# Will this change to a Trainium2 kernel pass its check?

The kernel runs 3 model parts in a row (f5, fnetb, gmlpl) on the 8 cores of one Trainium2 chip. It is written with Tile and Bass and kept as a source tree under src/, which a build step joins into one file. The check builds it, runs it in the instruction-level simulator with the race detector on, and compares the outputs with a reference. The source before the change passes.

## The change

~~~diff
--- a/src/f5/config.py
+++ b/src/f5/config.py
@@ -5,6 +5,6 @@
 EPS = 1e-6
 SCALE = 0.125
 PER_CORE = D // CORES
-WARM_MOD, WARM_ROPE, WARM_MIX, WARM_NORM, WARM_END = 60, 14, 30, 16, 12
+WARM_MOD, WARM_ROPE, WARM_MIX, WARM_NORM, WARM_END = 80, 14, 30, 16, 12
 WARM_TOP = 3
 
--- a/src/f5/front.py
+++ b/src/f5/front.py
@@ -13,25 +13,24 @@
     norms.append(first.tile(1))
     first.scale(0, norms[0])
     spread = rope.spread(nc, s, b)
+    norms.append(first.tile(2))
     first.scale(1, norms[1])
-    norms.append(first.tile(2))
-    first.scale(2, norms[2])
-    norms.append(first.tile(3))
-    first.scale(3, norms[3])
     free = rope.turn(nc, arena, s, b, consts, spread)
     cols.turn(nc, s, arena.bank16(2, cols.n), consts)
+    outs = [arena.bank(bank, 6, at=384) for bank in (0, 1)]
+    s.wait(nc.tensor, silu)
+    halves = [modulate.product(nc, s, b, outs[0], 0)]
+    norms.append(first.tile(3))
+    for a in (2, 3, 4):
+        first.scale(a, norms[a])
+        norms += [first.tile(a + 2)] if a < 4 else []
     first.turn(0, {2: cols.ready, 6: free[0], 7: free[1]})
     for a in (1, 2, 3):
         first.turn(a)
-    outs = [arena.bank(bank, 6, at=384) for bank in (6, 7)]
-    s.wait(nc.tensor, silu)
-    halves = [modulate.product(nc, s, b, outs[0], 0)]
-    norms += [first.tile(4), first.tile(5)]
-    first.scale(4, norms[4])
     halves.append(modulate.product(nc, s, b, outs[1], 1))
     own = modulate.own(nc, s, b, outs, halves, early.col("b_mod", 0, 6))
     first.scale(5, norms[5])
-    first.turn(4, {6: own, 7: own})
+    first.turn(4, {0: own})
     first.turn(5)
     consts.fill_rest(nc, s)
     s.keep(*b.w_mod.all(), b.silu[:, :], b.silu16[:, :], *b.x.all(), b.stats[:, :, :, :], b.mv[:, :, :], b.rstd[:, :, :], b.nbias[:, :, :],
~~~

## Review

The change moves the first modulate.product call ahead of the turns and the outs of both calls from banks 6 and 7 to banks 0 and 1. What does the whole of src/f5/front.py do before and after the changed lines, and which waits does it name?

~~~text
$ cat -n src/f5/front.py | sed -n '1,80p'
1	from concourse import mybir
2	from src.f5 import modulate, rope
3	from src.f5.config import KT
4	from src.f5.ln1 import FirstNorm
5	ALU = mybir.AluOpType
6	def run(nc, arena, s, b, consts, early, cols):
7	    consts.fill(nc, s)
8	    early.turn(nc, s, arena.bank16(0, early.n), consts, consts.ready)
9	    s.wait(nc.gpsimd, consts.filled)
10	    first = FirstNorm(nc, arena, s, b, consts)
11	    norms = [first.tile(0)]
12	    silu = modulate.silu_cond(nc, s, b, early)
13	    norms.append(first.tile(1))
14	    first.scale(0, norms[0])
15	    spread = rope.spread(nc, s, b)
16	    first.scale(1, norms[1])
17	    norms.append(first.tile(2))
18	    first.scale(2, norms[2])
19	    norms.append(first.tile(3))
20	    first.scale(3, norms[3])
21	    free = rope.turn(nc, arena, s, b, consts, spread)
22	    cols.turn(nc, s, arena.bank16(2, cols.n), consts)
23	    first.turn(0, {2: cols.ready, 6: free[0], 7: free[1]})
24	    for a in (1, 2, 3):
25	        first.turn(a)
26	    outs = [arena.bank(bank, 6, at=384) for bank in (6, 7)]
27	    s.wait(nc.tensor, silu)
28	    halves = [modulate.product(nc, s, b, outs[0], 0)]
29	    norms += [first.tile(4), first.tile(5)]
30	    first.scale(4, norms[4])
31	    halves.append(modulate.product(nc, s, b, outs[1], 1))
32	    own = modulate.own(nc, s, b, outs, halves, early.col("b_mod", 0, 6))
33	    first.scale(5, norms[5])
34	    first.turn(4, {6: own, 7: own})
35	    first.turn(5)
36	    consts.fill_rest(nc, s)
37	    s.keep(*b.w_mod.all(), b.silu[:, :], b.silu16[:, :], *b.x.all(), b.stats[:, :, :, :], b.mv[:, :, :], b.rstd[:, :, :], b.nbias[:, :, :],
38	           b.cs[:, :, :, :], b.cos2[:, :, :], b.sin2[:, :, :], by="pe act dve pool")
39	    s.keep(*arena.banks(*range(8)), by="pe act dve")
~~~

The front file and the diff show product half 0 moving ahead of first.turn(0) to (3), product half 1 staying between turns 3 and 4, and the outs of both moving to banks 0 and 1 at offset 384, while first.turn(4) now waits on own for bank 0 alone. Which banks, tiles and waits does FirstNorm use in tile, scale and turn?

~~~text
$ cat -n src/f5/ln1.py | sed -n '1,80p'
1	from src.common.norm import Norm
2	from src.f5.config import EPS, KD, KT
3	BY_DVE = (5,)
4	class FirstNorm:
5	    def __init__(self, nc, arena, s, b, consts):
6	        self.nc, self.arena, self.s, self.b, self.consts = nc, arena, s, b, consts
7	        self.ready = [None] * KT
8	    def tile(self, a):
9	        nc, s, b = self.nc, self.s, self.b
10	        norm = Norm(nc, s, EPS, b.stats[:, a, :, :], b.mv[:, a, :], b.rstd[:, a, :], self.consts.minus_half[:, :])
11	        for j in range(2):
12	            norm.part(j, b.x[a][:, j * 512 : (j + 1) * 512])
13	        norm.finish()
14	        return norm
15	    def scale(self, a, norm):
16	        b = self.b
17	        if a in BY_DVE:
18	            self.ready[a] = norm.by_dve(b.x[a], b.x[a])
19	        else:
20	            norm.bias(b.nbias[:, a, :])
21	            self.ready[a] = norm.by_act(b.x[a], b.x[a], b.nbias[:, a, :])
22	    def turn(self, a, free={}):
23	        nc, s, b = self.nc, self.s, self.b
24	        s.wait(nc.tensor, self.ready[a])
25	        for k in range(KD):
26	            s.wait(nc.tensor, free.get(k))
27	            out = self.arena.bank16(k, 128, at=a * 128)
28	            last = nc.tensor.transpose(out, b.x[a][:, k * 128 : (k + 1) * 128], self.consts.eye)
29	        return s.up("pe", last)
~~~

The front file showed calls of modulate.silu_cond, product and own, of which the diff moves only product half 0, with halves and outs handed to own. Which engines do they run on, what do they wait for, and what do they return as semaphores or counts?

~~~text
$ cat -n src/f5/modulate.py | sed -n '1,80p'
1	from concourse import mybir
2	from src.f5.config import KD
3	ALU, ACTF = mybir.AluOpType, mybir.ActivationFunctionType
4	def silu_cond(nc, s, b, cols):
5	    cond = cols.col("cond", 0, KD)
6	    s.wait(nc.scalar, cols.ready)
7	    s.wait(nc.vector, s.up("act", nc.scalar.activation(b.silu[:, :], cond, ACTF.Tanh, scale=0.5)))
8	    s.wait(nc.vector, s.up("dve", nc.vector.tensor_scalar(b.silu[:, :], b.silu[:, :], 1.0, 0.5, ALU.add, ALU.mult)))
9	    return s.up("dve", nc.vector.tensor_tensor(b.silu16[:, :], b.silu[:, :], cond, ALU.mult))
10	def product(nc, s, b, out, half):
11	    first = half * KD // 2
12	    for j in range(6):
13	        for k in range(first, first + KD // 2):
14	            last = nc.tensor.matmul(out[:, j : j + 1], b.w_mod[k][:, j * 128 : (j + 1) * 128], b.silu16[:, k : k + 1], start=k == first, stop=k == first + KD // 2 - 1)
15	    return s.up("pe", last)
16	def own(nc, s, b, outs, marks, bias):
17	    s.wait(nc.vector, marks[0])
18	    s.wait(nc.vector, s.up("dve", nc.vector.tensor_tensor(b.mod_own[:, :], outs[0], bias, ALU.add)))
19	    s.wait(nc.vector, marks[1])
20	    return s.up("dve", nc.vector.tensor_tensor(b.mod_own[:, :], outs[1], b.mod_own[:, :], ALU.add), b.mod_own[:, :])
21	def flat(b):
22	    return b.mod[:, :, :].rearrange("p r c -> p (r c)")
23	def one_plus(nc, s, b):
24	    pair = b.mod[:, :, :].rearrange("p r c -> p (r c)").rearrange("p (m k) -> p m k", k=KD)
25	    for m in (1, 4):
26	        last = s.up("dve", nc.vector.tensor_scalar_add(pair[:, m, :], pair[:, m, :], 1.0))
27	    return last
28	def turn_gates(nc, s, b, consts, out):
29	    s.wait(nc.vector, s.up("pe", nc.tensor.transpose(out, flat(b), consts.eye32)))
30	    return s.up("dve", nc.vector.tensor_copy(b.modT[:, :], out), b.modT[:, :])
31	def gates(nc, b, scratch):
32	    nc.sync.dma_start(out=scratch[:, :], in_=b.modT[:, :])
33	    for i, m in enumerate((2, 5)):
34	        row = scratch[8 * m : 8 * m + 8, :].rearrange("k p -> (k p)")
35	        nc.sync.dma_start(out=b.gates[:, i, :], in_=row.partition_broadcast(b.gates.shape[0]))
~~~

FirstNorm.turn writes bank16(k, 128, at=a*128), product writes six columns with start and stop flags, and own reads outs[0] then outs[1] on the vector engine. The code of ln1.py and modulate.py takes the helpers wait and up from s, and front.py takes keep, whose definitions are not yet shown.

~~~text
$ grep -rnE 'def (wait|up|keep|turn|fill|fill_rest|col|part|finish|by_act|by_dve|bias|run|load|all|bank|bank16)\(|^class ' src
src/gmlpl/total.py:2:def run(nc, arena, s, g, consts):
src/gmlpl/project.py:44:def run(nc, arena, s, g, cols, own, consts):
src/gmlpl/gate.py:45:def run(nc, arena, s, g, consts):
src/gmlpl/plan.py:3:class Buffers:
src/schedule.py:60:def run(tc, ins, outs):
src/common/norm.py:3:class Norm:
src/common/norm.py:7:    def part(self, j, x):
src/common/norm.py:9:    def finish(self):
src/common/norm.py:15:    def by_dve(self, out, x, mark=True):
src/common/norm.py:19:    def bias(self, out):
src/common/norm.py:22:    def by_act(self, out, x, bias):
src/common/warm.py:12:class Pulse:
src/common/section.py:3:class Section:
src/common/section.py:6:    def up(self, line, ins, *final):
src/common/section.py:14:    def wait(self, engine, *marks):
src/common/section.py:18:    def keep(self, *tensors, by):
src/common/section.py:27:class Sections:
src/common/arena.py:9:class Region:
src/common/arena.py:17:class Arena:
src/common/arena.py:26:    def bank(self, b, cols=BANK, rows=128, at=0):
src/common/arena.py:29:    def bank16(self, b, cols=2 * BANK, rows=128, at=0):
src/common/stream.py:2:class Stream:
src/common/stream.py:7:    def load(self, loads, queue=None):
src/common/consts.py:18:class Consts:
src/common/consts.py:39:    def fill(self, nc, s):
src/common/consts.py:44:    def fill_rest(self, nc, s):
src/common/columns.py:2:class Columns:
src/common/columns.py:10:    def load(self, name, vector):
src/common/columns.py:13:    def turn(self, nc, s, out, consts, wait=None):
src/common/columns.py:18:    def col(self, name, k=0, n=1):
src/common/pieces.py:3:class Rows:
src/common/pieces.py:10:    def all(self):
src/common/pieces.py:15:class Cols:
src/common/pieces.py:23:    def all(self):
src/fnetb/layer.py:5:def run(nc, arena, s, f, cols, consts, i, stream):
src/fnetb/tables.py:7:def turn(nc, arena, s, f, consts, bank):
src/fnetb/plan.py:4:class Buffers:
src/fnetb/vectors.py:3:def load(f, ins, i):
src/fnetb/ffn.py:4:def up(nc, arena, s, f, cols, i, marks):
src/build.py:43:class Module:
(51 lines in all)
~~~

The grep placed Section.up, wait and keep and the class Sections in section.py. How do the marks turn into semaphore counts, and does Section.wait take None?

~~~text
$ cat -n src/common/section.py | sed -n '1,75p'
1	from contextlib import contextmanager
2	LINES = ("pe", "act", "dve", "pool", "dma")
3	class Section:
4	    def __init__(self, sems):
5	        self.sems, self.count, self.done, self.kept = sems, dict.fromkeys(sems, 0), {}, []
6	    def up(self, line, ins, *final):
7	        step = 16 if line == "dma" else 1
8	        self.count[line] += step
9	        ins.then_inc(self.sems[line], step)
10	        mark = (self.sems[line], self.count[line])
11	        if final:
12	            self.done.setdefault(mark, []).extend(final)
13	        return mark
14	    def wait(self, engine, *marks):
15	        for mark in marks:
16	            if mark is not None:
17	                engine.wait_ge(*mark)
18	    def keep(self, *tensors, by):
19	        self.kept.append((tensors, by))
20	    def close(self):
21	        for line, n in self.count.items():
22	            if n:
23	                self.done.setdefault((self.sems[line], n), [])
24	        for tensors, by in self.kept:
25	            for line in by.split():
26	                self.done[(self.sems[line], self.count[line])].extend(tensors)
27	class Sections:
28	    def __init__(self, tc):
29	        self.tc, self.turn = tc, dict.fromkeys(LINES, 0)
30	        self.sems = {line: [tc.alloc_semaphore(f"{line}_{i}") for i in range(2)] for line in LINES}
31	    @contextmanager
32	    def open(self, name, lines):
33	        sems = {}
34	        for line in lines.split():
35	            sems[line] = self.sems[line][self.turn[line] % 2]
36	            self.turn[line] += 1
37	        s = Section(sems)
38	        with self.tc.tile_critical(name=name, done=s.done):
39	            yield s
40	            s.close()
~~~

The grep placed Arena.bank at line 26 and bank16 at line 29 of arena.py. In which units is the argument at counted for each, and are they one tensor of PSUM?

~~~text
$ cat -n src/common/arena.py | sed -n '1,60p'
1	from concourse import mybir
2	F32, BF16 = mybir.dt.float32, mybir.dt.bfloat16
3	BANK = 512
4	def nbytes(shape, dtype):
5	    n = 4 if dtype == F32 else 2
6	    for s in shape[1:]:
7	        n *= s
8	    return (n + 31) // 32 * 32
9	class Region:
10	    def __init__(self, at, size):
11	        self.at, self.end, self.next = at, at + size, at
12	    def take(self, shape, dtype):
13	        at = self.next
14	        self.next += nbytes(shape, dtype)
15	        assert self.next <= self.end, f"region overflows by {self.next - self.end} bytes"
16	        return at
17	class Arena:
18	    def __init__(self, nc, size):
19	        self.nc = nc
20	        block = nc.alloc_sbuf_tensor("arena", [128, size], mybir.dt.uint8)
21	        self.base, self.size = nc.lookup_mloc(block).addr, size
22	        self.psum = [nc.alloc_psum_tensor(f"banks{i}", [128, 2 * BANK], F32) for i in range(4)]
23	    def place(self, name, at, shape, dtype=BF16):
24	        assert 0 <= at and at + nbytes(shape, dtype) <= self.size, (name, at)
25	        return self.nc.alloc_sbuf_tensor_at(name, list(shape), dtype, offset=self.base + at)
26	    def bank(self, b, cols=BANK, rows=128, at=0):
27	        at += (b % 2) * BANK
28	        return self.psum[b // 2][:rows, at : at + cols]
29	    def bank16(self, b, cols=2 * BANK, rows=128, at=0):
30	        at += (b % 2) * 2 * BANK
31	        return self.psum[b // 2][:, :].bitcast(BF16)[:rows, at : at + cols]
32	    def banks(self, *numbers):
33	        return [self.psum[i][:, :] for i in sorted({b // 2 for b in numbers})]
~~~

The grep placed Norm.part, finish, by_dve, bias and by_act in norm.py, all of them used by FirstNorm.tile and scale, by_dve only for a=5. On which engines do they run and for which marks does each wait?

~~~text
$ cat -n src/common/norm.py | sed -n '1,40p'
1	from concourse import mybir
2	ALU, ACTF = mybir.AluOpType, mybir.ActivationFunctionType
3	class Norm:
4	    def __init__(self, nc, s, eps, parts, mv, rstd, minus_half):
5	        self.nc, self.s, self.eps = nc, s, eps
6	        self.parts, self.mv, self.rstd, self.minus_half = parts, mv, rstd, minus_half
7	    def part(self, j, x):
8	        self.last = self.s.up("dve", self.nc.vector.bn_stats(out=self.parts[:, j, :], in_=x))
9	    def finish(self):
10	        nc, s, mv = self.nc, self.s, self.mv
11	        s.wait(nc.vector, self.last)
12	        s.wait(nc.vector, s.up("dve", nc.vector.bn_aggr(out=mv[:, 0:2], in_=self.parts)))
13	        s.wait(nc.gpsimd, s.up("dve", nc.vector.tensor_scalar_add(mv[:, 1:2], mv[:, 1:2], self.eps)))
14	        self.ready = s.up("pool", nc.gpsimd.tensor_tensor(self.rstd, mv[:, 1:2], self.minus_half, ALU.pow))
15	    def by_dve(self, out, x, mark=True):
16	        self.s.wait(self.nc.vector, self.ready)
17	        ins = self.nc.vector.tensor_scalar(out, x, self.mv[:, 0:1], self.rstd, ALU.subtract, ALU.mult)
18	        return self.s.up("dve", ins)
19	    def bias(self, out):
20	        self.s.wait(self.nc.vector, self.ready)
21	        self.biased = self.s.up("dve", self.nc.vector.tensor_scalar(out, self.mv[:, 0:1], -1.0, self.rstd, ALU.mult, ALU.mult))
22	    def by_act(self, out, x, bias):
23	        self.s.wait(self.nc.scalar, self.biased)
24	        return self.s.up("act", self.nc.scalar.activation(out, x, ACTF.Identity, bias=bias, scale=self.rstd))
~~~

Arena.bank counts at in 4-byte and bank16 in 2-byte columns, so outs start at byte 1536 (384*4), where the transposes of a=5 end ((5*128+128)*2). Hazard one: own waits on marks[0] alone, then reads bank 0 while first.turn(0) to (3) may write it. Is a PSUM bank checked as a whole?

~~~text
$ grep -rnE '[Bb]ank.*(collision|conflict|same|race|concurren|read|fatal|hazard)|(same|one) (PSUM )?bank' docs
(library or docs, not printed)
~~~

The grep in docs pointed to 02-psum.md lines 183 to 206, which hold that engines are to be ordered by bank and quadrant, whatever the bytes. The norm and section files give the marks; hazard one turns on how the simulator treats a PSUM bank that one engine reads while another writes other columns. Which lines of the library speak of banks in the race detector or simulator?

~~~text
$ grep -rnE '[Bb]ank.*([Cc]ollision|[Cc]onflict|[Rr]ace|concurren|hazard)|([Cc]ollision|[Rr]ace|[Cc]onflict).*[Bb]ank' lib/concourse
(library or docs, not printed)
~~~

The grep in lib/ pointed to race_detector.pyi line 44, the class PsumBankConflict. How does that stub describe the pair of accesses that raises it, and what counts as ordered?

~~~text
$ cat -n lib/concourse/race_detector.pyi | sed -n '1,75p'
(library or docs, not printed)
~~~

Section.close ties the kept tensors to the last counts, and Sections.open wraps the work in tile_critical. The grep in docs pointed to 02-tile.md line 171 on what Tile leaves unordered, and to line 303 on PSUM bank serialisation. What do the lines around 171 say of critical sections: are the body's own accesses ordered?

~~~text
$ cat -n docs/trainium-docs/programming-models/02-tile.md | sed -n '135,195p'
(library or docs, not printed)
~~~

The detector stub and 02-psum.md showed that two engines that use the same quadrant of one bank need an order, whatever the bytes. Does the check confirm a bank conflict between own's read of bank 0 and first.turn?

## Verdict

1. The change puts product half 0 ahead of first.turn(0) to (3), moves outs from banks 6 and 7 to banks 0 and 1, and raises WARM_MOD to 80.
2. Bytes: bank(..., at=384) starts at 384*4 = 1536. In ln1.py line 27 the last transpose ends at (5*128+128)*2 = 1536. No byte is shared.
3. Old guard: product half 0 wrote bank 6 after turns 0 to 3. After it the tensor engine had product half 1 in bank 7, and turn 4 waited for own on banks 6 and 7. No transpose could meet own's reads.
4. Now modulate.py line 17 waits for marks[0] alone, and line 18 reads bank 0 on the vector engine. Turns 0 to 3 follow that mark on the tensor engine and write bank 0 at k=0. They wait for ready[a], cols.ready and free (ln1.py lines 24 and 26), and none of these comes from own. The wait for marks[1] stands after the read. Tile leaves the order of a critical body's instructions among themselves to the kernel.
5. The detector asks for an order between engines by bank and quadrant, whatever the bytes, so PsumBankConflict should fire. This weighs most.
6. Bank 1 is safe: its read waits for marks[1], and turn 4 waits for own.
7. Deadlock: silu, norms 2 to 5 and scales 2 to 4 depend on nothing behind product half 0. No cycle.

Forecast: data race.

## The check

~~~text
tile_stack_f5_fnetb_gmlpl.py: 40 modules, 1371 lines
E   concourse.bass_interp.WorkerRaceCondition: Worker process crashed during simulation: 1 (exit code 1), 2 (exit code 1), 3 (exit code 1), 4 (exit code 1), 5 (exit code 1), 6 (exit code 1), 7 (exit code 1), 8 (exit code 1)
E   Worker 1 raised bass_rust.PsumBankConflict: PSUM bank conflict (core 0): DVE READ(banks0) and the earlier PE WRITE(banks0) both use PSUM bank 0, partitions 0-31, and nothing orders them: the earlier instruction is PE instruction #63 and engine DVE is only synchronized with PE instructions through #38. Two engines may not access one 2048-byte PSUM bank within the same 32-partition quadrant at the same time, reads included and whether or not their bytes overlap (here partitions 0-127 on PE and 0-127 on DVE): the bank is one single-ported RAM per partition and the hardware does not arbitrate. On trn2 the NEFF runs to completion and NRT reports TRAINIUM_NC_ERROR_TYPE_PSUM_COLLISION (NRT_EXEC_COMPLETED_WITH_ERR, code 1004), a colliding read can return corrupted data and a colliding Activation or DVE write is mostly dropped; measured for every pairing of a PE write, an Activation read or write and a DVE read or write in one block, clean across quadrants and across banks. Order the two with a semaphore wait, or put them on different banks. (neuron-cc's scheduler fences such pairs, in a 
E   Prior Instruction I-490 :  PE Matmult wait:S[act_0]>=7 out=[dt.bfloat16@banks0_set+384:[[2048, 128], [1, 128]]] in=[dt.bfloat16@timed_kernel/tables_96_set:[[400, 128], [1, 128]], dt.bfloat16@timed_kernel/f5_x_1_122_set+1024:[[2048, 128], [1, 128]]] start_tensor_calc=True stop_tensor_calc=True is_transpose=True tile_size=(128, 128) tile_position=(0, 0)  layer=timed_kernel
E   Current Instruction I-523 : DVE TensorTensor wait:S[pe_0]>=5 out=[dt.float32@timed_kernel/f5_mod_own_157_set:[[6, 128], [1, 6]]] in=[dt.float32@banks0_set+384:[[1024, 128], [1, 6]], dt.float32@timed_kernel/early_cols_102_set+8:[[14, 128], [1, 6]]] op=AluOpType.add  update:S[dve_0]++1 layer=timed_kernel
E   Prior WRITE AP: PhysicalAccessPattern(ap=[[2048, 128], [1, 128]], offset=384, dtype=dt.bfloat16, dynamic_ap_info=None, memref='banks0', memsetref='banks0_set', shape_register=None, bass_ap=None)
E   Current READ AP: PhysicalAccessPattern(ap=[[1024, 128], [1, 6]], offset=384, dtype=dt.float32, dynamic_ap_info=None, memref='banks0', memsetref='banks0_set', shape_register=None, bass_ap=None)
E   Prior Instruction Traceback:
E     File "test_sim_stack_f5_fnetb_gmlpl.py", line 1161, in test_tile_stack_f5_fnetb_gmlpl
E       _rtest()
E     File "test_sim_stack_f5_fnetb_gmlpl.py", line 867, in test_tile_stack_f5_fnetb_gmlpl
E       _ret = tile_stack_f5_fnetb_gmlpl_kernel(tc, ins, outs)
E     File "src/main.py:15, in tile_stack_f5_fnetb_gmlpl_kernel
E       schedule__run(tc, ins, outs)
E     File "src/schedule.py:81, in schedule__run
E       f5_front__run(nc, arena, s, b, consts, early, cols)
E     File "src/f5/front.py:29, in f5_front__run
E       first.turn(a)
E     File "src/f5/ln1.py:28, in turn
E       last = nc.tensor.transpose(out, b.x[a][:, k * 128 : (k + 1) * 128], self.consts.eye)
E   Current Instruction Traceback:
E     File "test_sim_stack_f5_fnetb_gmlpl.py", line 1161, in test_tile_stack_f5_fnetb_gmlpl
E       _rtest()
E     File "test_sim_stack_f5_fnetb_gmlpl.py", line 867, in test_tile_stack_f5_fnetb_gmlpl
E       _ret = tile_stack_f5_fnetb_gmlpl_kernel(tc, ins, outs)
E     File "src/main.py:15, in tile_stack_f5_fnetb_gmlpl_kernel
E       schedule__run(tc, ins, outs)
E     File "src/schedule.py:81, in schedule__run
E       f5_front__run(nc, arena, s, b, consts, early, cols)
E     File "src/f5/front.py:31, in f5_front__run
E       own = f5_modulate__own(nc, s, b, outs, halves, early.col("b_mod", 0, 6))
E     File "src/f5/modulate.py:18, in f5_modulate__own
E       s.wait(nc.vector, s.up("dve", nc.vector.tensor_tensor(b.mod_own[:, :], outs[0], bias, f5_modulate__ALU.add)))
E   (The other workers' errors are in this exception's `raised`, and on stderr.)
1 failed
~~~

## Finding the cause

The check confirmed the bank conflict between own's read of bank 0 and a first.turn transpose, with the vector engine waiting on pe_0>=5. All eight banks likely take transposes, so moving outs would not part them. Does one wait for marks[1] before both reads of own cure the conflict, and does any other fault then show?

The message names PsumBankConflict on bank 0: the vector read at modulate.py line 18 against the transpose at ln1.py line 28 called from front.py line 29, a turn of a in (1, 2, 3). The read waits for pe_0>=5, which is product half 0: early.turn raises the count to 1, the two rope.turn loops to 2 and 3, cols.turn to 4, product to 5. The change moved that product ahead of turns 0 to 3 and put outs[0] in bank 0, where each turn writes at k=0. Nothing orders those later transposes with the read, and bytes do not matter. marks[1], the product after turn 3 on the tensor engine, covers turns 0 to 3 and product half 0; first.turn(4) already waits for own at k=0, so the other side is closed.

~~~diff
--- a/src/f5/modulate.py
+++ b/src/f5/modulate.py
@@ -14,9 +14,8 @@
             last = nc.tensor.matmul(out[:, j : j + 1], b.w_mod[k][:, j * 128 : (j + 1) * 128], b.silu16[:, k : k + 1], start=k == first, stop=k == first + KD // 2 - 1)
     return s.up("pe", last)
 def own(nc, s, b, outs, marks, bias):
-    s.wait(nc.vector, marks[0])
+    s.wait(nc.vector, marks[1])
     s.wait(nc.vector, s.up("dve", nc.vector.tensor_tensor(b.mod_own[:, :], outs[0], bias, ALU.add)))
-    s.wait(nc.vector, marks[1])
     return s.up("dve", nc.vector.tensor_tensor(b.mod_own[:, :], outs[1], b.mod_own[:, :], ALU.add), b.mod_own[:, :])
 def flat(b):
     return b.mod[:, :, :].rearrange("p r c -> p (r c)")
~~~

The kernel likely passes. Both reads of own follow every transpose of turns 0 to 3 and both products, and turns 4 and 5 follow own. Product half 0 stays ahead of the turns. The wait adds no cycle, because turns 1 to 3 and product half 1 need nothing from own.

~~~text
tile_stack_f5_fnetb_gmlpl.py: 40 modules, 1370 lines
Relative error of output 0 in the simulator: 2.490e-03
Relative error of output 1 in the simulator: 4.566e-03
Relative error of output 2 in the simulator: 6.131e-03
1 passed
~~~

The fix was run again with one part left out at a time (lines of the changed kernel):
- src/f5/modulate.py:17: needed; without it: E   concourse.bass_interp.WorkerRaceCondition: Worker process crashed during simulation: 1 (exit code 1), 2 (exit code 1), 3 (exit code 1), 4 (exit code 1), 5 (exit code 1), 6 (exit code 1), 7 (exit c
- src/f5/modulate.py:19: not needed, the check passes without it.

What is left of the fix, which passes:

~~~diff
--- a/src/f5/modulate.py
+++ b/src/f5/modulate.py
@@ -14,7 +14,7 @@
             last = nc.tensor.matmul(out[:, j : j + 1], b.w_mod[k][:, j * 128 : (j + 1) * 128], b.silu16[:, k : k + 1], start=k == first, stop=k == first + KD // 2 - 1)
     return s.up("pe", last)
 def own(nc, s, b, outs, marks, bias):
-    s.wait(nc.vector, marks[0])
+    s.wait(nc.vector, marks[1])
     s.wait(nc.vector, s.up("dve", nc.vector.tensor_tensor(b.mod_own[:, :], outs[0], bias, ALU.add)))
     s.wait(nc.vector, marks[1])
     return s.up("dve", nc.vector.tensor_tensor(b.mod_own[:, :], outs[1], b.mod_own[:, :], ALU.add), b.mod_own[:, :])
~~~

## Why

In the changed front.py, product half 0 writes bank 0, first.turn(0) to (3) then write other bytes of that bank at k=0, and own in modulate.py reads it on the vector engine behind a wait for marks[0], pe_0>=5, which those turns follow. The check raised PsumBankConflict on bank 0: the transpose at column 384, that of a=3, against own's read, with nothing ordering them. With line 17 waiting for marks[1], which follows turn 3 on the tensor engine, the check passed; with that edit left out, it failed again.

In these runs own's reads held where each front transpose or product into the bank being read either came no later than the mark awaited or stood behind a wait for own, and the read of bank 0 failed where transposes lay between, although they wrote other bytes.

Read before the verdict: src/f5/front.py:1-80, src/f5/ln1.py:1-80, src/f5/modulate.py:1-80, src/common/section.py:1-75, src/common/arena.py:1-60, src/common/norm.py:1-40, lib/concourse/race_detector.pyi:1-75, docs/trainium-docs/programming-models/02-tile.md:135-195.
